# Will this change to a Trainium2 kernel pass its check?

The kernel runs 3 model parts in a row (falcon, hunyuan, whisper) on the 8 cores of one Trainium2 chip. It is written with Tile and Bass and kept as a source tree under src/, which a build step joins into one file. The check builds it, runs it in the instruction-level simulator with the race detector on, and compares the outputs with a reference. The source before the change passes.

## The change

~~~diff
--- a/src/hunyuan/attention.py
+++ b/src/hunyuan/attention.py
@@ -38,7 +38,7 @@
         chain(nc, st[:, j, 0:384], [(k.kT[:, h, block(2 * pair + j)], k.qT[:, h, block(3 * hf, 3)])])
     exp_shifted(nc, u["pt"][:, 2 * pair:2 * pair + 2, :], st[:, :, 0:384])
 def weigh_values(k, u, i):
-    nc, (hf, h) = k.nc, u["id"]
+    nc, (_, h) = k.nc, u["id"]
     if i == 0:
         u["pv"] = k.bank("pv", [128, 3, E + 1], F32)
     chain(nc, u["pv"][:, i, :], [(u["pt"][:, t, block(i)], k.V[:, t, h, :]) for t in range(NT)])
--- a/src/hunyuan/plan.py
+++ b/src/hunyuan/plan.py
@@ -28,7 +28,7 @@
     k.x = [outbuf[t // 2].view(D, 4 * (t % 2), 4) for t in range(NT)]
     k.x_stored = stored
 def to_self_attention(k):
-    tc, nc, gates = k.tc, k.nc, k.gates
+    nc, gates = k.nc, k.gates
     k.start()
     k.Kall = k.keep("Kall", [128, 8, 2, M_TXT], BF, "early")
     k.Vall = k.keep("Vall", [128, 8, 2, 2, E + 1], BF, "early")
--- a/src/whisper/loads.py
+++ b/src/whisper/loads.py
@@ -25,7 +25,7 @@
     plan = [vectors(k), w_qkv, mem(0) + k.w_ck.loads(), mem(1, 2), w_o + mem(3)]
     plan += [mem(4, 5) + k.w_cq.loads(), k.w_cv.loads()]
     k.first += [load.tile[:] for load in [*w_qkv, *k.w_ck.loads(), *k.w_cq.loads(), *k.w_cv.loads()]]
-    k.stream.section("whisper", plan)
+    k.stream.section("whisper", plan, in_flight=2, limit_from=2)
 def vectors(k):
     rows = [
         ("rowsA", D, ("g_a", "b_a")), ("rowsB", D, ("g_c", "b_c", "g_m", "b_m")),
--- a/src/whisper/self_attn.py
+++ b/src/whisper/self_attn.py
@@ -56,7 +56,7 @@
 def self_scores(k, h):
     nc = k.nc
     if h == 0:
-        k.s_ps = [k.bank("s", [T, T], F32) for n in range(2)]
+        k.s_ps = [k.bank("s", [T, T], F32) for _ in range(2)]
         k.s_mx = k.keep("s_mx", [T, 3])
         k.s_nm = k.keep("s_nm", [T, 3])
         k.s_sum = k.keep("s_sum", [T, 3])
~~~

## Review

The change adds in_flight=2 and limit_from=2 to the section call for whisper in src/whisper/loads.py; the other hunks only rename or drop local names. Where are section, in_flight and limit_from defined and used across src/?

~~~text
$ grep -rnE 'in_flight|limit_from|\.section\(|def section' src
src/hunyuan/plan.py:26:    k.stream.section("hunyuan", [vectors[0:2], plan_m01[0:1], plan_m01[1:2], plan_m01[2:], vectors[2:], plan_wqkv(k)])
src/hunyuan/plan.py:41:    k.stream.section("first", [plan_m2, gates[0], plan_text(k), plan_late_vectors(k) + k.wo.loads()])
src/hunyuan/plan.py:80:    k.stream.section("second", [k.wcq.loads(), co[:4], k.gates[1], co[4:]])
src/whisper/loads.py:28:    k.stream.section("whisper", plan)
src/common/stream.py:25:    def section(self, name, plan, in_flight=None, limit_from=0):
src/common/stream.py:36:                if in_flight and i >= limit_from:
src/common/stream.py:37:                    nc.sync.wait_ge(sems[i - in_flight], total[i - in_flight])
src/falcon/down.py:43:    def section():
src/falcon/qkv.py:14:            emit = lambda w=w, part=part, tag=name + str(part): k.stream.section(tag, [[w.load(part)]])
src/falcon/ln1.py:69:                return k.stream.plain(load) if parts > 1 else k.stream.section(f"x{b}", [[load]])
src/falcon/ln1.py:76:            k.stream.section(f"x{tag}", [[Load(x[tag][:], [(x[tag][:], k.ins["x"][bass.ds(row, P), :])], queue)]])
~~~

The definition starts at src/common/stream.py line 25; with in_flight set, lines 36 and 37 put a nc.sync wait_ge on sems[i - in_flight] for i at or above limit_from. No caller in src/ passes the argument today. What does the whole of stream.py do with semaphores, totals, queues and critical sections?

~~~text
$ cat -n src/common/stream.py | sed -n '1,80p'
1	from typing import NamedTuple
2	from src.common.ordering import hold, wait_for
3	RING = 24
4	class Load(NamedTuple):
5	    tile: object
6	    parts: list
7	    queue: object = None
8	def rows_of(ap):
9	    return ap.rearrange("(o n) -> o n", o=1)
10	class Gate:
11	    def __init__(self, sem):
12	        self.sem = sem
13	class Stream:
14	    def __init__(self, tc):
15	        self.tc, self.nc = tc, tc.nc
16	        self.ring = [tc.alloc_semaphore(f"stream{i}") for i in range(RING)]
17	        self.turn = 0
18	    def _sem(self):
19	        self.turn += 1
20	        return self.ring[(self.turn - 1) % RING]
21	    def gate(self, name):
22	        return Gate(self.tc.alloc_semaphore(name))
23	    def open_gate(self, gate, ap, engine):
24	        hold(engine, ap).then_inc(gate.sem, 1)
25	    def section(self, name, plan, in_flight=None, limit_from=0):
26	        nc = self.nc
27	        sems = [None if isinstance(group, Gate) else self._sem() for group in plan]
28	        total = [0 if sem is None else 16 * sum(len(load.parts) for load in group) for sem, group in zip(sems, plan)]
29	        done = {(s, n): [load.tile for load in group] for s, n, group in zip(sems, total, plan) if s is not None}
30	        assert len({sem.num for sem, _ in done}) == len(done), "a section takes more semaphores than the ring has"
31	        with nc.named_scope("load_" + name), self.tc.tile_critical(name="load_" + name, done=done):
32	            for i, (sem, group) in enumerate(zip(sems, plan)):
33	                if sem is None:
34	                    nc.sync.wait_ge(group.sem, 1)
35	                    continue
36	                if in_flight and i >= limit_from:
37	                    nc.sync.wait_ge(sems[i - in_flight], total[i - in_flight])
38	                for load in group:
39	                    for out, src in load.parts:
40	                        (load.queue or nc.sync).dma_start(out=out, in_=src).then_inc(sem, 16)
41	    def plain(self, *loads, queue=None):
42	        for load in loads:
43	            for out, src in load.parts:
44	                last = (load.queue or queue or self.nc.sync).dma_start(out=out, in_=src)
45	        return last
46	    def after_arrival(self, name, loads, ap):
47	        with self.nc.named_scope("load_" + name):
48	            hold(self.nc.sync, ap)
49	            self.plain(*loads)
50	    def behind(self, loads, inst):
51	        for n, load in enumerate(loads):
52	            first = self.plain(load)
53	            if n == 0:
54	                wait_for(self.tc, first, inst, "keep bulk loads out of the exchange's way")
~~~

Stream.section puts a wait on nc.sync for group i-in_flight's full total; each DMA adds 16 to its own group's ring semaphore. Open hazards: a wait whose count other increments reach, a sync engine block (deadlock), tiles overwritten early. What are the groups, tiles and queues in loads.py?

~~~text
$ cat -n src/whisper/loads.py | sed -n '1,75p'
1	from src.common.base import BF, NC
2	from src.common.stream import Load
3	from src.common.vectors import rows_load, side_by_side
4	from src.common.weights import Weight, rows_along
5	from src.whisper.config import CW, D, NF, NK, NM, UP
6	def weight(k, name, cols, per=None, n=NK, **how):
7	    return Weight(k, name, rows_along(k.ins[name][:, :], n), n, cols, per, **how)
8	def load_first(k):
9	    ins, early = k.ins, "early"
10	    k.w_qkv = [weight(k, "w_" + n, CW, frame=early) for n in "qkv"]
11	    k.w_ck = weight(k, "w_ck", 320, 5, frame=early)
12	    k.mem = [k.ahead(f"mem{f}", [128, D], BF) for f in range(NF)]
13	    k.w_cv = weight(k, "w_cv", 320, 5, frame=early)
14	    k.w_oO = k.ahead("w_oO", [128, NC, CW], BF)
15	    k.w_oC = k.ahead("w_oC", [128, 2, CW], BF)
16	    k.w_cq = weight(k, "w_cq", CW, frame=early)
17	    memr = ins["mem"][:, :].rearrange("(f p) d -> p f d", p=128)
18	    wo = ins["w_o"][:, :].rearrange("(i r) c -> r i c", r=320)
19	    mid = ins["w_o"][:, :].rearrange("(i r) c -> i r c", r=320)[:, 128:192].rearrange("i (s q) c -> i s (q c)", q=2)
20	    def mem(*fs):
21	        return [Load(k.mem[f], [(k.mem[f][:], memr[:, f])]) for f in fs]
22	    w_o = [Load(k.w_oO, [(k.w_oO[:, 0::2], wo[0:128]), (k.w_oO[:, 1::2], wo[192:320])])]
23	    w_o += [Load(k.w_oC, [(k.w_oC[:].rearrange("p q c -> p (q c)"), mid)])]
24	    w_qkv = [w.load(0) for w in k.w_qkv]
25	    plan = [vectors(k), w_qkv, mem(0) + k.w_ck.loads(), mem(1, 2), w_o + mem(3)]
26	    plan += [mem(4, 5) + k.w_cq.loads(), k.w_cv.loads()]
27	    k.first += [load.tile[:] for load in [*w_qkv, *k.w_ck.loads(), *k.w_cq.loads(), *k.w_cv.loads()]]
28	    k.stream.section("whisper", plan)
29	def vectors(k):
30	    rows = [
31	        ("rowsA", D, ("g_a", "b_a")), ("rowsB", D, ("g_c", "b_c", "g_m", "b_m")),
32	        ("rowsO", CW, ("b_o", "b_co", "b_down")), ("b_ck", 320, ("b_ck",)), ("b_cv", 320, ("b_cv",)), ("b_cq", CW, ("b_cq",)), ("b_up", UP, ("b_up",)),
33	    ]
34	    loads = []
35	    for name, width, inputs in rows:
36	        tile = k.ahead(name, [len(inputs), width], BF)
37	        setattr(k, name, tile)
38	        loads.append(rows_load(k, tile, inputs))
39	    k.b_qkv = k.ahead("b_qkv", [1, 3 * CW], BF)
40	    return loads + [side_by_side(k, k.b_qkv, ("b_q", "b_k", "b_v"), CW)]
41	def late_weights(k):
42	    k.w_coO = k.at("w_coO", [128, NC, CW], BF)
43	    k.w_coC = k.at("w_coC", [64, 4, CW], BF)
44	    wco = k.ins["w_co"][:, :].rearrange("(i r) c -> r i c", r=320)
45	    k.w_up = weight(k, "w_up", UP, 1, whole=True)
46	    k.w_down = weight(k, "w_down", D, 1, NM, whole=True)
47	    co = [Load(k.w_coO, [(k.w_coO[:, 0::2], wco[0:128])]), Load(k.w_coO, [(k.w_coO[:, 1::2], wco[192:320])])]
48	    co += [Load(k.w_coC, [(k.w_coC[:], wco[128:192])])]
49	    return co + k.w_up.loads() + k.w_down.loads(split=2)
~~~

Whisper's plan has seven groups, i = 0 to 6. Which pages in docs describe tile_critical and done?

~~~text
$ grep -rnE 'tile_critical|done=' docs
(library or docs, not printed)
~~~

The grep pointed to docs/trainium-docs/programming-models/02-tile.md, lines 118 to 160, on critical sections. What do those lines say of counts at entry and of a raw wait inside the body on a semaphore listed in done?

~~~text
$ cat -n docs/trainium-docs/programming-models/02-tile.md | sed -n '114,174p'
(library or docs, not printed)
~~~

For a section with done=, line 157 of 02-tile.md answers the count part: what a listed semaphore already counts when the section opens is put on top of the value of a wait_ge on it in the body. Line 153 is on memory: Tile holds an instruction of the body back behind prior work on the same tensors that this instruction uses. Which code makes the Stream, handles the list k.first, and uses nc.sync?

~~~text
$ grep -rnE 'load_first|late_weights|\.first\b|def ahead|nc\.sync|stream\.(plain|behind|after_arrival|open_gate|gate)|def (hold|wait_for)|Stream\(' src
src/hunyuan/plan.py:23:def load_first(k):
src/hunyuan/plan.py:99:    k.stream.open_gate(k.gates[1], k.Vall[:], nc.gpsimd)
src/hunyuan/plan.py:128:    k.stream.after_arrival("wm345", [*plan_m345, *k.wup.loads()], k.Vall[:])
src/hunyuan/plan.py:164:    k.stream.after_arrival("w_down", k.wdn.loads(), k.rall[:])
src/hunyuan/mod.py:46:        k.stream.open_gate(gate, dst, nc.vector)
src/hunyuan/ffn.py:77:    store = lambda: rows.store(k.nc.sync, k.out[block(tt), :])
src/hunyuan/context.py:9:        self.gates = [self.stream.gate(f"gate{i}") for i in range(2)]
src/hunyuan/oproj.py:17:    k.stream.plain(Load(k.xown, rows, queue))
src/whisper/mlp.py:107:    for ap in k.first:
src/whisper/mlp.py:108:        hold(k.nc.sync, ap)
src/whisper/mlp.py:115:    for queue, first in ((nc.scalar, 4), (nc.sync, 0)):
src/whisper/plan.py:11:from src.whisper.loads import late_weights
src/whisper/plan.py:46:    k.first += [t[:] for t in shared if t is not k.OUT]
src/whisper/plan.py:102:    bg.stream += late_weights(k)
src/whisper/plan.py:150:    k.stream.behind(bg.stream, k.mark["x2s"])
src/whisper/loads.py:8:def load_first(k):
src/whisper/loads.py:27:    k.first += [load.tile[:] for load in [*w_qkv, *k.w_ck.loads(), *k.w_cq.loads(), *k.w_cv.loads()]]
src/whisper/loads.py:41:def late_weights(k):
src/whisper/background.py:20:                self.k.stream.behind([self.stream.pop(0)], self.k.last)
src/whisper/context.py:12:        self.first = []
src/whisper/context.py:13:    def ahead(self, name, shape, dtype):
src/whisper/context.py:15:        self.first.append(tile[:])
src/schedule.py:4:from src.hunyuan.plan import ffn, load_first as load_hunyuan, take_rows as take_x, to_self_attention, to_x1, to_x2
src/schedule.py:6:from src.whisper.loads import load_first as load_whisper
src/common/stream.py:34:                    nc.sync.wait_ge(group.sem, 1)
src/common/stream.py:37:                    nc.sync.wait_ge(sems[i - in_flight], total[i - in_flight])
src/common/stream.py:40:                        (load.queue or nc.sync).dma_start(out=out, in_=src).then_inc(sem, 16)
src/common/stream.py:44:                last = (load.queue or queue or self.nc.sync).dma_start(out=out, in_=src)
src/common/stream.py:48:            hold(self.nc.sync, ap)
src/common/context.py:15:        self.stream = Stream(tc)
src/common/ordering.py:2:def wait_for(tc, inst, after, reason):
src/common/ordering.py:7:def hold(engine, ap):
src/falcon/down.py:13:        cols = bass.ds(xor_index(k.core.on(k.nc.sync) % 4, i) * DC, DC)
src/falcon/down.py:17:    plain = lambda part: lambda: k.stream.plain(w.load(part))
src/falcon/down.py:87:    for g, (eng, queue) in enumerate((("sp", k.nc.sync), ("act", k.nc.scalar) if free else ("sp", k.nc.sync))):
src/falcon/constants.py:31:        return k.stream.plain(Load(raw, src))
src/falcon/constants.py:52:        emit = lambda part=part: k.stream.plain(Load(rows.tile, [part], nc.gpsimd))
src/falcon/constants.py:89:        k.stream.plain(Load(k.ka, parts, nc.gpsimd))
src/falcon/constants.py:112:    load = lambda: k.stream.plain(on_all_partitions(k, slope, ["slope"], HC), queue=nc.gpsimd)
src/falcon/up.py:11:        rows = bass.ds(xor_index(k.core.on(k.nc.sync) % 4, t // 4) * DC, DC)
(48 lines in all)
~~~

The queue of each load in the groups bears on whether a wait on nc.sync can block. Which queue does Weight give its loads, and how many parts has each load?

~~~text
$ cat -n src/common/weights.py | sed -n '1,75p'
1	from src.common.base import BF, P
2	from src.common.stream import Load
3	from src.common.tensor import chain
4	def rows_apart(src):
5	    return src.rearrange("(t p) c -> p t c", p=P)
6	def rows_along(src, n):
7	    return src.rearrange("(p t) c -> p t c", t=n)
8	class Weight:
9	    def __init__(self, k, key, src, n, cols, per=None, whole=False, plus=0, name=None, frame=None):
10	        self.n, self.cols, self.per = n, cols, per or n
11	        self.src = src if callable(src) else lambda t0, m: src[:, t0 : t0 + m, :]
12	        def place(t0, m):
13	            if key in k.memory.places:
14	                return k.at(key, [P, m, cols], BF, name, plus + 2 * cols * t0)
15	            return k.keep(name or key, [P, m, cols], BF, frame)
16	        one, self.chunks = place(0, n) if whole else None, []
17	        for t0 in range(0, n, self.per):
18	            m = min(self.per, n - t0)
19	            tile = one if whole else place(t0, m)
20	            self.chunks.append((tile, tile[:, t0 : t0 + m, :] if whole else tile[:], t0, m))
21	    def row(self, t):
22	        _, part, t0, _ = self.chunks[t // self.per]
23	        return part[:, t - t0, :]
24	    def load(self, i, queue=None, cols=None):
25	        tile, part, t0, m = self.chunks[i]
26	        if cols is None:
27	            return Load(tile, [(part, self.src(t0, m))], queue)
28	        return Load(tile, [(part[:, :, cols], self.src(t0, m)[:, :, cols])], queue)
29	    def loads(self, split=1):
30	        if split == 1:
31	            return [self.load(i) for i in range(len(self.chunks))]
32	        width = self.cols // split
33	        ranges = [slice(lo, lo + width) for lo in range(0, self.cols, width)]
34	        return [self.load(i, cols=cols) for i in range(len(self.chunks)) for cols in ranges]
35	    def _ends(self, ts, last):
36	        return dict(first=ts[0] == 0, last=ts[-1] == self.n - 1 if last is None else last)
37	    def stationary(self, nc, out, act, cols=slice(None), ts=None, last=None):
38	        ts = ts or range(self.n)
39	        return chain(nc, out, [(self.row(t)[:, cols], act(t)) for t in ts], **self._ends(ts, last))
40	    def moving(self, nc, out, act, cols=slice(None), ts=None, last=None):
41	        ts = ts or range(self.n)
42	        return chain(nc, out, [(act(t), self.row(t)[:, cols]) for t in ts], **self._ends(ts, last))
~~~

The vectors group also has loads from rows_load and side_by_side. Which queue and how many parts do these give?

~~~text
$ cat -n src/common/vectors.py | sed -n '1,60p'
1	from src.common.base import BF, P
2	from src.common.stream import Load, rows_of
3	from src.common.tensor import turn
4	class Stack:
5	    def __init__(self, k, title, vectors):
6	        self.at, self.parts, self.height = {}, [], 0
7	        cuts = [v if isinstance(v, tuple) else (v, 0) for v in vectors]
8	        counts = [(k.ins[name].shape[0] - lo) // P for name, lo in cuts]
9	        self.tile = k.keep(title, [sum(counts), P], BF)
10	        for (name, lo), n in zip(cuts, counts):
11	            rows = slice(self.height, self.height + n)
12	            self.parts.append((self.tile[rows, :], k.ins[name][lo : lo + P * n].rearrange("(n p) -> n p", p=P)))
13	            self.at[name] = self.height
14	            self.height += n
15	    def load(self):
16	        return Load(self.tile, self.parts)
17	    def turn(self, k, ps):
18	        return turn(k.nc, [(ps[:, 0 : self.height], self.tile[:])], k.ident)
19	def rows_load(k, tile, names):
20	    return Load(tile, [(tile[n : n + 1], rows_of(k.ins[name][:])) for n, name in enumerate(names)])
21	def side_by_side(k, tile, names, width):
22	    return Load(tile, [(tile[:, i * width : (i + 1) * width], rows_of(k.ins[n])) for i, n in enumerate(names)])
23	def on_all_partitions(k, tile, names, width):
24	    rows = tile.shape[0]
25	    src = [rows_of(k.ins[n]).to_broadcast([rows, width]) for n in names]
26	    return Load(tile, [(tile[:, i * width : (i + 1) * width], ap) for i, ap in enumerate(src)])
~~~

Weights, vectors and mem loads carry no queue in these lines, so stream.py line 40 puts them on nc.sync, in group order. The rename hunk in attention.py drops hf: does weigh_values still use it anywhere?

~~~text
$ cat -n src/hunyuan/attention.py | sed -n '22,70p'
22	    chain(nc, s[:, 0:n], [(k.qT[:, h, block(3 * hf + i)], k.kT[:, h, keys.start:keys.stop])])
23	    row_max(nc, u["neg"][:, i, part:part + 1], s[:, 0:n], negate=True)
24	def max_row(k, u):
25	    nc, (hf, h) = k.nc, u["id"]
26	    row = k.bank("row", [128, 384], F32)
27	    neg = k.negb.next()
28	    nc.vector.tensor_tensor(neg[:], u["neg"][:, :, 0], u["neg"][:, :, 1], ALU.min)
29	    for i in range(3):
30	        to_row(nc, row[96:97, block(i)], neg[:, i:i + 1], k.ident)
31	    copy(nc, ACT, k.qT[96:97, h, block(3 * hf, 3)], row[96:97, :])
32	def exp_scores(k, u, pair):
33	    nc, (hf, h) = k.nc, u["id"]
34	    if pair == 0:
35	        u["pt"] = k.pt.next()
36	    st = k.stps.next()
37	    for j in range(2):
38	        chain(nc, st[:, j, 0:384], [(k.kT[:, h, block(2 * pair + j)], k.qT[:, h, block(3 * hf, 3)])])
39	    exp_shifted(nc, u["pt"][:, 2 * pair:2 * pair + 2, :], st[:, :, 0:384])
40	def weigh_values(k, u, i):
41	    nc, (hf, h) = k.nc, u["id"]
42	    if i == 0:
43	        u["pv"] = k.bank("pv", [128, 3, E + 1], F32)
44	    chain(nc, u["pv"][:, i, :], [(u["pt"][:, t, block(i)], k.V[:, t, h, :]) for t in range(NT)])
45	    if i == 2:
46	        divide_by_sums(nc, u["mix"][:, :, E * h:E * h + E], u["pv"], k.rec.next()[:])
47	def maxima(k, n, part, *tiles):
48	    cut = 512 if n < 2 else 384
49	    for i in tiles:
50	        score_max(k, k.units[n], i, part, range(cut, T) if part else range(0, cut))
51	@scoped
52	def early_max(k, n):
53	    for i in range(3):
54	        score_max(k, k.units[n], i, 0, range(0, 512), k.bank("se", [128, 512], F32))
55	@scoped
56	def self_attention(k, second, last):
57	    def E_(n, pair):
58	        exp_scores(k, k.units[n], pair)
59	    def V(n, i):
60	        weigh_values(k, k.units[n], i)
61	    def M(n, part, i):
62	        maxima(k, n, part, i)
63	    def R(n):
64	        max_row(k, k.units[n])
65	    def X(hf):
66	        k.exchange.broadcast(k.mixg[hf][:], k.units[2 * hf]["mix"][:], alone=hf == 1,
67	                             rearrange="R (S j) t f -> S (t j) R f", sizes={"j": 16, "t": 3})
68	    for n in range(2):
69	        for i in range(3):
70	            score_max(k, k.units[n], i, 1, range(512, T), k.bank("se", [128, 512], F32))
~~~

weigh_values, lines 40 to 46, does not use hf, so that hunk is inert. Does to_self_attention in src/hunyuan/plan.py still use tc below line 31?

~~~text
$ grep -rnE '\btc\b|^def |s_ps' src/hunyuan/plan.py
23:def load_first(k):
27:def take_rows(k, outbuf, stored):
30:def to_self_attention(k):
31:    tc, nc, gates = k.tc, k.nc, k.gates
76:def to_x1(k):
102:def to_x2(k):
153:def ffn(k, load_next):
~~~

In src/hunyuan/plan.py tc stands on line 31 alone, so dropping it is inert; in the printed hunk the element of self_scores' list comprehension does not use the loop variable n. Is Stream, context.py line 15, one shared ring or one per layer?

~~~text
$ cat -n src/common/context.py | sed -n '1,50p'
1	from src.common.arena import Arena
2	from src.common.base import F32, P
3	from src.common.constants import Constants
4	from src.common.evacuate import Drain
5	from src.common.exchange import Exchange
6	from src.common.layout import check
7	from src.common.stream import Stream
8	from src.common.tensor import warm
9	from src.common.topology import CoreIndex
10	class Program:
11	    def __init__(self, tc, ins, outs, stack):
12	        self.tc, self.nc, self.ins, self.outs = tc, tc.nc, ins, outs
13	        check()
14	        self.arena = Arena(tc, stack)
15	        self.stream = Stream(tc)
16	        stack.enter_context(tc.manual_schedule())
17	        self.exchange = Exchange(tc, stack)
18	        self.consts = Constants(tc.nc, self.arena)
19	        self.drain = Drain(tc)
20	        self.core = CoreIndex()
21	class Context:
22	    def __init__(self, program, name, out, memory):
23	        self.tc, self.nc, self.out = program.tc, program.nc, program.outs[out]
24	        self.arena, self.stream, self.exchange = program.arena, program.stream, program.exchange
25	        self.consts, self.core, self.ident = program.consts, program.core, program.consts.ident
26	        self.drain = program.drain
27	        self.ins = {k[len(name) + 1 :]: v for k, v in program.ins.items() if k.startswith(name + "_")}
28	        self.memory, self.rings = memory, {}
29	        self.at, self.bank = memory.at, memory.bank
30	    def keep(self, name, shape, dtype=F32, frame=None):
31	        return self.memory.keep(name, shape, dtype, frame)
32	    def ring(self, key, shape, dtype, n=1, frame=None):
33	        return self.memory.ring(key, shape, dtype, n, frame)
34	    def warm(self, n, bank, operand):
35	        warm(self.nc, n, [self.bank("warm", [P, 512], F32, at=bank)[:]], operand)
36	    def next(self, key, shape, dtype, n):
37	        if key not in self.rings:
38	            self.rings[key] = self.ring(key, shape, dtype, n)
39	        return self.rings[key].next()
~~~

Context.py line 15 shows one ring in Program for all layers, and line 16 a manual schedule, so engine order likely follows the trace. The rule for sections under the manual schedule is still to be seen. What does 02-tile.md say of manual_schedule and engine order?

~~~text
$ grep -rnE 'manual_schedule|Manual schedule' docs/trainium-docs/programming-models/02-tile.md
(library or docs, not printed)
~~~

By 02-tile.md line 184, inside a manual_schedule region without engines=, as context.py line 16 opens it, every engine issues in written order. The hazards of the in_flight wait are weighed: count, engine block, memory reuse, later nc.sync work. Does the changed kernel pass the check?

## Verdict

1. The one change in behaviour is in src/whisper/loads.py: groups 2 to 6 of section "whisper" each get a wait on nc.sync for group i-2 (stream.py lines 36-37). The other hunks are inert: weigh_values does not use hf, tc stands only on line 31 of hunyuan/plan.py, and the element of self_scores' list comprehension does not use the loop variable n.
2. Count: stream.py lines 27-30 give each group its own semaphore, and total is 16 per part; line 40 adds 16 per part. The wait therefore needs the full total. Line 29 lists these semaphores in done, and what a listed semaphore already counts when the section opens is put on top of the value of a wait_ge on it in the body (02-tile.md line 157). This closes the count.
3. Block: the plan has no Gate, so sems[i-2] is never None. Weight.load, mem, the w_o loads, rows_load and side_by_side set no queue, so the awaited DMAs stand earlier on nc.sync itself. Program's manual schedule, opened without engines= (context.py line 16), keeps every engine in written order (02-tile.md line 184). The wait needs nothing behind it.
4. Memory: in a section with done=, Tile holds an instruction of the body back behind prior work on the same tensors that this instruction uses (02-tile.md line 153). The change removes none of these waits, and done is unchanged for later readers.
5. Later nc.sync work (the store of hunyuan/ffn.py line 77, the hold of whisper/mlp.py line 108) can start later. The exchange code was not opened, so a hand-timed reuse there stays open, but is likely ordered by Tile. The heaviest risk, a deadlock, comes out closed by step 3.

Forecast: passes.

## The check

~~~text
tile_stack_falcon_hunyuan_whisper.py: 50 modules, 3395 lines
Relative error of output 0 in the simulator: 4.741e-03
Relative error of output 1 in the simulator: 5.486e-03
Relative error of output 2 in the simulator: 7.072e-03
1 passed
~~~

## What the pass rests on

The passed kernel waits on group i - 2. Does the kernel hang once line 37 waits on group i, which nc.sync starts only behind that wait?

In src/common/stream.py line 37, the index i - in_flight makes nc.sync wait for loads that nc.sync itself started two groups earlier, in the written order. With index i, the wait for the full total of group i stands ahead of the DMAs of group i on the same engine, and the printed lines of stream.py give no other increment of that semaphore inside the section. At i = 2 nc.sync should then stop for good, so the run on the cores should likely hang on a stream semaphore.

~~~diff
--- a/src/common/stream.py
+++ b/src/common/stream.py
@@ -34,7 +34,7 @@
                     nc.sync.wait_ge(group.sem, 1)
                     continue
                 if in_flight and i >= limit_from:
-                    nc.sync.wait_ge(sems[i - in_flight], total[i - in_flight])
+                    nc.sync.wait_ge(sems[i], total[i])
                 for load in group:
                     for out, src in load.parts:
                         (load.queue or nc.sync).dma_start(out=out, in_=src).then_inc(sem, 16)
~~~

Deadlock of the run, likely not of the build: nc.sync waits for the semaphore of group 2 of section "whisper" before its own DMAs, and the message likely names a stream semaphore.

~~~text
tile_stack_falcon_hunyuan_whisper.py: 50 modules, 3395 lines
E   concourse.bass_interp.DeadlockException: Deadlock detected!
Core 0 deadlocked waiting for Sem122 (stream21), sem=0 is_ge 48 in I-57758
Core 0 deadlocked waiting for Sem172 (PE_88), sem=3862 is_ge 3872 in I-19351
Core 0 deadlocked waiting for Sem122 (stream21), sem=0 is_ge 48 in I-27885
Core 0 deadlocked waiting for Sem172 (PE_88), sem=3862 is_ge 3867 in I-19328
Core 0 deadlocked waiting for Sem171 (Activation_88), sem=365 is_ge 369 in I-62119
(cores stuck: [0, 1, 2, 3, 4, 5, 6, 7]; every core's waits and its program are in check.log)
1 failed
~~~

## Why

In the version that passed, line 37 of src/common/stream.py makes nc.sync wait, from group 2 of section "whisper" on, for the full total of group i - 2. The loads of that plan name no queue, so line 40 starts them on nc.sync, and the awaited ones stand ahead of the wait in written order. With index i in place of i - in_flight, the wait stands ahead of the DMAs of its own group, and all eight cores hung; the printed messages include waits for stream21 at 0, needing 48. That run bears out the order alone; the runs do not isolate the count or the ordering of reused bytes. In these runs, a wait on nc.sync for a group of loads that nc.sync itself starts held with those loads written ahead of it and hung with them written behind it.

Read before the verdict: src/common/stream.py:1-80, src/whisper/loads.py:1-75, docs/trainium-docs/programming-models/02-tile.md:114-174, src/common/weights.py:1-75, src/common/vectors.py:1-60, src/hunyuan/attention.py:22-70, src/common/context.py:1-50.
